# Will this change to a Trainium2 kernel pass its check?

The kernel runs 3 model parts in a row (fastc, vitl, phimoe) on the 8 cores of one Trainium2 chip. It is written with Tile and Bass and kept as a source tree under src/, which a build step joins into one file. The check builds it, runs it in the instruction-level simulator with the race detector on, and compares the outputs with a reference. The source before the change passes.

## The change

~~~diff
--- a/src/common/consts.py
+++ b/src/common/consts.py
@@ -8,20 +8,20 @@
         self.pick = at("pick", [128, 4, WIDE], BF16)
         self.half = at("half", [128, 8], F32)
         self.tops = at("tops", [128, 4, 128], BF16)
-    def make(self, m):
+    def make(self, m, done):
         g, pool = m.nc.gpsimd, m.pool
         pool.wait(pool.did(g.memset(self.ident[:, :], 0.0)))
         first = pool.did(g.affine_select(out=self.ident[:, :], in_=self.ident[:, :], compare_op=ALU.not_equal, fill=1.0, base=0,
                                          pattern=[[-1, 128]], channel_multiplier=1))
-        pool.did(g.memset(self.half[:, :], -0.5))
-        pool.did(g.memset(self.tops[:, :, :], 0.0))
+        done.at(first, self.ident)
+        done.at(pool.did(g.memset(self.half[:, :], -0.5)), self.half)
         pool.wait(pool.did(g.memset(self.pick[:, :, :], 0.0)))
-        pool.did(g.affine_select(out=self.pick[:, :, :], in_=self.pick[:, :, :], compare_op=ALU.not_equal, fill=1.0, base=0,
-                                 pattern=[[-32, 4], [0, WIDE]], channel_multiplier=1))
+        done.at(pool.did(g.affine_select(out=self.pick[:, :, :], in_=self.pick[:, :, :], compare_op=ALU.not_equal, fill=1.0, base=0,
+                                         pattern=[[-32, 4], [0, WIDE]], channel_multiplier=1)), self.pick)
         pool.wait(first)
-        pool.did(g.tensor_scalar(self.minus[:, :], self.ident[:, :], -1.0, None, ALU.mult))
-    def all(self):
-        return [self.ident, self.minus, self.pick, self.half, self.tops]
+        done.at(pool.did(g.tensor_scalar(self.minus[:, :], self.ident[:, :], -1.0, None, ALU.mult)), self.minus, self.ident)
+    def make_rest(self, m, done):
+        done.at(m.pool.did(m.nc.gpsimd.memset(self.tops[:, :, :], 0.0)), self.tops)
 def add_row(m, out, rows, j, n, first=True, last=False):
     return m.nc.tensor.matmul(out, lhsT=m.const.pick[:, j, 0:n], rhs=rows, start=first, stop=last)
 
--- a/src/fastc/start.py
+++ b/src/fastc/start.py
@@ -47,20 +47,21 @@
         load_first(m, f, done)
         load_rest(m, f, done, stream)
     with section(m, "constants") as done:
-        f.norm.clear(m)
-        m.const.make(m)
-        for t in (*(x[:, :] for x in f.norm.xn), f.mix_got[:, :, :]):
-            m.pool.did(nc.gpsimd.memset(t, 0.0))
-        done.pool = [*m.const.all(), f.norm.mv, f.mix_got]
+        cleared = f.norm.clear(m)
+        m.const.make(m, done)
         for x in f.norm.xn:
-            done.at(m.pool.now(), x)
+            done.at(pool.did(nc.gpsimd.memset(x[:, :], 0.0)), x)
+        m.const.make_rest(m, done)
+        done.at(pool.did(nc.gpsimd.memset(f.mix_got[:, :, :], 0.0)), f.mix_got)
+        done.at(cleared, f.norm.mv)
     with section(m, "first_norm") as done:
-        keep_warm(m, 11)
+        act.did(nc.scalar.activation(out=f.rinv[:, 0:1], in_=m.const.half[0:ROWS, 0:1], func=ACT.Silu))
+        done.at(f.early.turn(m, 5), f.early.cols, m.arena.pairs[2])
+        keep_warm(m, 8)
         pe.did(nc.tensor.matmul(m.arena.bank(0)[:, 0:128], lhsT=m.const.ident[:, :], rhs=m.const.ident[:, :], start=True, stop=True))
-        act.did(nc.scalar.activation(out=f.rinv[:, 0:1], in_=m.const.half[0:ROWS, 0:1], func=ACT.Silu))
         for g, t in enumerate(f.norm.norm_both(m, [lambda g=g: (f.xin[:, g, :], None) for g in range(GROUPS)], EPS)):
             done.at(t, f.norm.xn[g])
-        done.pe = [m.const.ident, m.const.pick, m.arena.pairs[0]]
+        done.pe = [f.early.rows, m.const.ident, m.const.pick, m.arena.pairs[0], m.arena.pairs[2]]
         done.act = [m.const.half, f.rinv]
         done.dve = [f.xin, *f.norm.own()]
         done.pool = [m.const.half, f.norm.mv, f.norm.rstd]
@@ -68,12 +69,10 @@
     def __init__(self, m, f):
         self.m, self.f = m, f
     def before(self):
-        m, f = self.m, self.f
-        ticks = [c.turn(m, bank, scaled) for c, bank, scaled in ((f.early, 5, ()), (f.taps, 4, (("taps", 0, 36, 0.5),)))]
-        m.act.wait(ticks[0])
-        m.dve.wait(ticks[1])
+        pass
     def emit(self):
         m, f, nc, dve = self.m, self.f, self.m.nc, self.m.dve
+        dve.wait(f.taps.turn(m, 4, (("taps", 0, 36, 0.5),)))
         for k in range(4):
             for j in range(TAPS):
                 dve.did(nc.vector.tensor_scalar(f.diag[:, k, j, :], m.const.ident[:, :], f.taps("taps", 4 * j + k), None, ALU.mult))
@@ -108,7 +107,7 @@
         act.did(nc.scalar.copy(out=f.trigT[:, :, :].rearrange("p j t -> p (j t)"), in_=m.arena.bank16(1)[:, 0 : 2 * OWN]))
     def last(self, done):
         f, m = self.f, self.m
-        done.pe += [f.early.rows, f.taps.rows, f.late.rows, f.trig]
+        done.pe += [f.taps.rows, f.late.rows, f.trig]
         done.at(self.wqk, f.wqk, f.wq, f.wk)
         done.act += [f.trig, f.angles, f.late.cols, f.trigT, m.arena.pairs[0]]
         done.at(self.made, f.diag, f.taps.cols, m.const.ident, m.const.minus, f.rot, f.qT, f.kT, f.V)
--- a/src/schedule.py
+++ b/src/schedule.py
@@ -24,7 +24,7 @@
 from src.vitl.state import Vitl
 def fastc(m, f, v, h, stream):
     start(m, f, stream)
-    ffn(m, f, f.xin, "f1", f.f1up, f.f1down, Meanwhile(m, f), then_norm(m, f, EPS), 3)
+    ffn(m, f, f.xin, "f1", f.f1up, f.f1down, Meanwhile(m, f), then_norm(m, f, EPS), 5)
     with opened(m, [f.qT[0:64, :], f.kT[0:64, :]], 2) as cc:
         queries_keys(m, f)
         cc.send(*to_heads(f))
~~~

## Review

The diff moves the early column turn into the first_norm section of src/fastc/start.py, splits the constants' releases, and changes the last argument of ffn from 3 to 5. This look reads src/fastc/start.py from its top: which tiles, waits and done lists surround the constants and first_norm sections before the change?

~~~text
$ cat -n src/fastc/start.py | sed -n '1,80p'
1	from src.common.engines import section
2	from src.common.names import ACT, ALU
3	from src.common.stream import hold
4	from src.common.warm import keep_warm
5	from src.fastc.config import EPS, GROUPS, HALO, OWN, ROWS, TAPS
6	def load_first(m, f, done):
7	    nc, x, edge = m.nc, m.ins["fastc_x"], m.tc.alloc_semaphore("in_edges")
8	    in_x = m.tc.alloc_semaphore("in_x")
9	    q, pid, p = nc.sync, m.pid, nc.scalar.partition_id()
10	    for queue, out, first, n in ((q, f.xin[HALO:ROWS, 0, :], pid * OWN, 80), (nc.scalar, f.xin[0:80, 1, :], p * OWN + 80, 80),
11	                                 (q, f.xin[0:HALO, 0, :], ((pid + 7) & 7) * OWN + (OWN - HALO), HALO), (nc.scalar, f.xin[80:ROWS, 1, :], ((p + 1) & 7) * OWN, HALO)):
12	        queue.dma_start(out=out, in_=x[m.ds(first, n), :]).then_inc(in_x, 16)
13	    f.early.load(m, done, nc.scalar)
14	    f.taps.load(m, done, nc.scalar)
15	    table = nc.inline_tensor(m.np.array([[r > 0, r < 7] for r in range(8)], dtype="float32"), name="fc_edges")
16	    q.dma_start(out=f.mask[:, :], in_=table[m.ds(pid, 1), :].to_broadcast([128, 2])).then_inc(edge, 16)
17	    done.more.update({(in_x, 64): [f.xin], (edge, 16): [f.mask]})
18	def load_rest(m, f, done, stream):
19	    q, i = m.nc.sync, m.ins
20	    in_rows, in_angles = (m.tc.alloc_semaphore("in_" + k) for k in ("rows", "angles"))
21	    stream.emit(done, 0, 1)
22	    for k in f.row_at:
23	        m.nc.scalar.dma_start(out=f.row_in(k), in_=i["fastc_" + k][0:512].unsqueeze(0)).then_inc(in_rows, 16)
24	    r = f.late.n - 8
25	    f.late.load(m, done, q, [(f.late.rows[r : r + 8, 64 * c : 64 * c + 64], i["fastc_b_" + k].rearrange("(h e) -> h e", e=64)) for c, k in enumerate("qk")])
26	    for j, k in enumerate(("fastc_cos", "fastc_sin")):
27	        q.dma_start(out=f.angles[:, j, :, :], in_=i[k].rearrange("(g p) n -> p g n", p=80)).then_inc(in_angles, 16)
28	    stream.emit(done, 2, 3)
29	    done.more.update({(in_rows, 16 * len(f.row_at)): [f.rows], (in_angles, 32): [f.angles]})
30	def load_small(m, f, v, h):
31	    with section(m, "load_small") as done:
32	        hold(m, (f.mix_got,))
33	        in_out, q = m.tc.alloc_semaphore("in_out_rows"), m.nc.sync
34	        for k, t in f.bc.items():
35	            q.dma_start(out=t[:, :], in_=m.ins["fastc_" + k].unsqueeze(0).to_broadcast([ROWS, 512])).then_inc(in_out, 16)
36	        done.more[(in_out, 32)] = [*f.bc.values(), f.mix_got]
37	        v.load(m, done)
38	        h.load(m, done)
39	def start(m, f, stream):
40	    nc, pe, act, pool = m.nc, m.pe, m.act, m.pool
41	    with section(m, "zeros") as done:
42	        for t in (f.early.rows[:, :], f.late.rows[:, :], f.rows[:, :, :]):
43	            m.dve.did(nc.vector.memset(t, 0.0))
44	        done.at((m.dve, 1), f.early.rows)
45	        done.dve = [f.rows, f.late.rows]
46	    with section(m, "first_loads") as done:
47	        load_first(m, f, done)
48	        load_rest(m, f, done, stream)
49	    with section(m, "constants") as done:
50	        f.norm.clear(m)
51	        m.const.make(m)
52	        for t in (*(x[:, :] for x in f.norm.xn), f.mix_got[:, :, :]):
53	            m.pool.did(nc.gpsimd.memset(t, 0.0))
54	        done.pool = [*m.const.all(), f.norm.mv, f.mix_got]
55	        for x in f.norm.xn:
56	            done.at(m.pool.now(), x)
57	    with section(m, "first_norm") as done:
58	        keep_warm(m, 11)
59	        pe.did(nc.tensor.matmul(m.arena.bank(0)[:, 0:128], lhsT=m.const.ident[:, :], rhs=m.const.ident[:, :], start=True, stop=True))
60	        act.did(nc.scalar.activation(out=f.rinv[:, 0:1], in_=m.const.half[0:ROWS, 0:1], func=ACT.Silu))
61	        for g, t in enumerate(f.norm.norm_both(m, [lambda g=g: (f.xin[:, g, :], None) for g in range(GROUPS)], EPS)):
62	            done.at(t, f.norm.xn[g])
63	        done.pe = [m.const.ident, m.const.pick, m.arena.pairs[0]]
64	        done.act = [m.const.half, f.rinv]
65	        done.dve = [f.xin, *f.norm.own()]
66	        done.pool = [m.const.half, f.norm.mv, f.norm.rstd]
67	class Meanwhile:
68	    def __init__(self, m, f):
69	        self.m, self.f = m, f
70	    def before(self):
71	        m, f = self.m, self.f
72	        ticks = [c.turn(m, bank, scaled) for c, bank, scaled in ((f.early, 5, ()), (f.taps, 4, (("taps", 0, 36, 0.5),)))]
73	        m.act.wait(ticks[0])
74	        m.dve.wait(ticks[1])
75	    def emit(self):
76	        m, f, nc, dve = self.m, self.f, self.m.nc, self.m.dve
77	        for k in range(4):
78	            for j in range(TAPS):
79	                dve.did(nc.vector.tensor_scalar(f.diag[:, k, j, :], m.const.ident[:, :], f.taps("taps", 4 * j + k), None, ALU.mult))
80	        zero = [dve.did(nc.vector.memset(t, 0.0)) for t in (f.rot[:, :], f.qT[:, :], f.kT[:, :])][-1]
~~~

Lines 70-74 issue both turns and make act wait for the early tick and dve for the taps tick; the change keeps the dve wait and drops the act one. This grep follows turn, norm.clear, own, early and cols from the hunks: where are they defined, and who reads f.early or f.taps?

~~~text
$ grep -rnE 'def turn|def clear|def own|def now|def at\(|def keep_warm|def section|def norm_both|f\.early|f\.taps|def ffn|\.before\(|class Columns|class Norm|Columns\(|def hold' src
src/vitl/project.py:8:def turn_bias(m, v):
src/vitl/state.py:11:        self.cols = Columns(m, "vl", [(k, i["vitl_" + k]) for k in keys])
src/common/warm.py:8:def keep_warm(m, n, bank=0):
src/common/arena.py:10:    def at(self, name, shape, dtype):
src/common/engines.py:17:    def now(self):
src/common/engines.py:22:    def at(self, tick, *tensors):
src/common/engines.py:26:def section(m, name):
src/common/stream.py:4:def hold(m, tensors):
src/common/columns.py:2:class Columns:
src/common/columns.py:19:    def turn(self, m, bank, scaled=(), line=None):
src/common/norms.py:2:class Norm:
src/common/norms.py:11:    def clear(self, m):
src/common/norms.py:30:    def norm_both(self, m, made, eps):
src/common/norms.py:38:    def own(self):
src/phimoe/state.py:9:        self.cols = Columns(m, "ph", [(k, i["phimoe_" + k]) for k in ("g_a", "b_a")], spare=2)
src/fastc/start.py:13:    f.early.load(m, done, nc.scalar)
src/fastc/start.py:14:    f.taps.load(m, done, nc.scalar)
src/fastc/start.py:42:        for t in (f.early.rows[:, :], f.late.rows[:, :], f.rows[:, :, :]):
src/fastc/start.py:44:        done.at((m.dve, 1), f.early.rows)
src/fastc/start.py:72:        ticks = [c.turn(m, bank, scaled) for c, bank, scaled in ((f.early, 5, ()), (f.taps, 4, (("taps", 0, 36, 0.5),)))]
src/fastc/start.py:79:                dve.did(nc.vector.tensor_scalar(f.diag[:, k, j, :], m.const.ident[:, :], f.taps("taps", 4 * j + k), None, ALU.mult))
src/fastc/start.py:111:        done.pe += [f.early.rows, f.taps.rows, f.late.rows, f.trig]
src/fastc/start.py:114:        done.at(self.made, f.diag, f.taps.cols, m.const.ident, m.const.minus, f.rot, f.qT, f.kT, f.V)
src/fastc/final.py:18:def turn_out(m, f, g):
src/fastc/state.py:12:        self.early = Columns(m, "fc_early", [(k, v(k)) for k in KEYS_EARLY])
src/fastc/state.py:13:        self.late = Columns(m, "fc", [(k, v(k)) for k in KEYS], spare=8)
src/fastc/state.py:14:        self.taps = Columns(m, "fc_taps", [("taps", v("taps").rearrange("j f -> (j f)"))])
src/fastc/state.py:56:        return (self.early if key in KEYS_EARLY else self.late)(key, k)
src/fastc/conv.py:58:        def turned_mix(g):
src/fastc/conv.py:83:        def turned_dw(g):
src/fastc/ffn.py:21:def ffn(m, f, x, tag, up, down, meanwhile, tail, warm, now=(0, 1)):
src/fastc/ffn.py:23:    rows, columns = 16 // len(down), f.early if tag == "f1" else f.late
src/fastc/ffn.py:26:        meanwhile.before()
~~~

The grep placed turn at src/common/columns.py:19, clear at src/common/norms.py:11 and ffn at src/fastc/ffn.py:21. This look reads columns.py from that definition: what does turn wait on, which engine copies into cols, and what tick does it return?

~~~text
$ cat -n src/common/columns.py | sed -n '1,45p'
1	from src.common.names import BF16, F32
2	class Columns:
3	    def __init__(self, m, name, vectors, spare=0):
4	        self.at, rows = {}, 0
5	        for key, v in vectors:
6	            self.at[key] = rows
7	            rows += v.shape[0] // 128
8	        rows += spare
9	        assert rows <= 128
10	        self.name, self.vectors, self.n = name, vectors, rows
11	        self.rows = m.arena.at(name + "_rows", [128, 128], BF16)
12	        self.cols = m.arena.at(name + "_cols", [128, rows], F32)
13	    def load(self, m, done, queue, more=()):
14	        moves = [(self.rows[self.at[k] : self.at[k] + v.shape[0] // 128, :], v.rearrange("(k p) -> k p", p=128)) for k, v in self.vectors]
15	        sem = m.tc.alloc_semaphore("in_" + self.name)
16	        for out, src in [*moves, *more]:
17	            queue.dma_start(out=out, in_=src).then_inc(sem, 16)
18	        done.more[(sem, 16 * (len(moves) + len(more)))] = [self.rows]
19	    def turn(self, m, bank, scaled=(), line=None):
20	        out = m.arena.bank16(bank)[:, 0 : self.n]
21	        t = m.pe.did(m.nc.tensor.transpose(out, self.rows[0 : self.n, :], m.const.ident[0 : self.n, 0 : self.n]))
22	        if line is m.act:
23	            m.act.wait(t)
24	            return m.act.did(m.nc.scalar.copy(out=self.cols[:, :], in_=out))
25	        m.dve.wait(t)
26	        t = m.dve.did(m.nc.vector.tensor_copy(out=self.cols[:, :], in_=out))
27	        for key, k, n, factor in scaled:
28	            m.dve.wait(t)
29	            c = self.cols[:, self.at[key] + k : self.at[key] + k + n]
30	            t = m.dve.did(m.nc.vector.tensor_scalar(c, c, factor, None, m.alu.mult))
31	        return t
32	    def __call__(self, key, k=0):
33	        c = self.at[key] + k
34	        return self.cols[:, c : c + 1]
~~~

The grep placed ffn at src/fastc/ffn.py:21, with meanwhile.before() at line 26 and f.early chosen as columns for tag f1 at line 23. This look reads that file: which bank does ffn write, where is keep_warm or warm used, and what does act wait for before it reads the early columns?

~~~text
$ cat -n src/fastc/ffn.py | sed -n '1,75p'
1	from src.common.consts import add_row
2	from src.common.engines import Banks, section
3	from src.common.names import ACT, ALU
4	from src.common.norms import Turner, in_turn
5	from src.common.warm import keep_warm
6	from src.fastc.config import GROUPS, HIDDEN, ROWS
7	def add_bias(m, out, rows, r, n):
8	    return m.nc.tensor.matmul(out, lhsT=rows[:, :], rhs=m.const.ident[:, r : r + 1].to_broadcast([128, n]), start=False, stop=True)
9	def up_tiles(m, f, up, tag, hT, banks):
10	    nc, pe, act, ticks = m.nc, m.pe, m.act, []
11	    for t in range(16):
12	        b, w, c = banks.take(), up[t * len(up) // 16], t * 128 % (HIDDEN // len(up))
13	        ps = m.arena.bank(b)[:, 0 : GROUPS * ROWS].rearrange("p (g t) -> p g t", g=GROUPS)
14	        for i, k in enumerate(in_turn(4)):
15	            pe.wait(hT[0][k], hT[1][k])
16	            last = nc.tensor.matmul(ps, lhsT=w[:, k, c : c + 128], rhs=f.hT[:, :, k, :], start=i == 0, stop=i == 3)
17	        act.wait(pe.did(last))
18	        ticks.append(act.did(nc.scalar.activation(out=f.hid[:, :, t, :], in_=ps, func=ACT.Silu, bias=f.cols(f"b_{tag}up", t))))
19	        banks.give(b, ticks[t])
20	    return ticks
21	def ffn(m, f, x, tag, up, down, meanwhile, tail, warm, now=(0, 1)):
22	    nc, pe, act, s = m.nc, m.pe, m.act, f.norm
23	    rows, columns = 16 // len(down), f.early if tag == "f1" else f.late
24	    row, at = f.row("b_" + tag + "down")
25	    with section(m, "ffn_" + tag) as done:
26	        meanwhile.before()
27	        turner, hT = Turner(m, done, f.hT, ROWS), []
28	        for g in range(GROUPS):
29	            turner.flip(lambda k: s.xn[g][:, 128 * k : 128 * k + 128], 4)
30	            done.at(pe.now(), s.xn[g])
31	            keep_warm(m, 3 if g else warm, 3)
32	            hT.append(turner.scaled(f.hT[:, g, :, :], 4, lambda k: f.cols("g_" + tag, k), lambda k: f.cols("b_" + tag, k), alone=g == 0))
33	        meanwhile.emit()
34	        hid = up_tiles(m, f, up, tag, hT, Banks(m, (0, 1, 2, 3)))
35	        meanwhile.later(hid[1])
36	        done.at(pe.now(), f.hT, m.arena.pairs[0], m.arena.pairs[1])
37	        done.at(act.now(), m.arena.pairs[0], m.arena.pairs[1])
38	        for g in range(GROUPS):
39	            ps = m.arena.bank(4 + g)[0:ROWS, :]
40	            add_row(m, ps, row, at, ROWS)
41	            for k in range(16):
42	                pe.wait(hid[k])
43	                last = nc.tensor.matmul(ps, lhsT=f.hid[:, g, k, :], rhs=down[k // rows][:, k % rows, :], start=False, stop=k == 15)
44	            made = pe.did(last)
45	            if g in now:
46	                join(m, f, done, x, g, made, tail)
47	            if g == 0:
48	                meanwhile.between()
49	        meanwhile.end()
50	        done.pe += [*up, *down, f.rows, m.const.ident, m.const.pick, f.hid, m.arena.pairs[2]]
51	        done.act += [columns.cols, f.hid]
52	        done.dve += [f.x, *s.own(), columns.cols]
53	        done.pool += [s.rstd, s.mv, m.const.half]
54	        meanwhile.last(done)
55	def join(m, f, done, x, g, made, tail):
56	    m.dve.wait(made)
57	    t = m.dve.did(m.nc.vector.scalar_tensor_tensor(f.x[:, g, :], m.arena.bank(4 + g)[0:ROWS, :], 0.5, x[:, g, :], ALU.mult, ALU.add))
58	    done.at(t, m.arena.pairs[2], x.tensor if hasattr(x, "tensor") else x)
59	    tail(done, g, t)
60	def then_norm(m, f, eps):
61	    def tail(done, g, tick):
62	        done.at(f.norm.norm(m, g, f.x[:, g, :], eps, tick), f.norm.xn[g])
63	    return tail
~~~

columns.py 20-31 shows that turn without line copies on dve and returns a dve tick; ffn.py 32 passes f.cols to turner.scaled, and line 18 reads it on act. The reads of early cols in ffn.py now rest on whatever section hands over. This look reads src/common/engines.py: what do done.at, done.more, did, wait and section do?

~~~text
$ cat -n src/common/engines.py | sed -n '1,80p'
1	from contextlib import contextmanager
2	class Line:
3	    def __init__(self, sem, engine):
4	        self.engine, self.sem, self.n, self.seen = engine, sem, 0, {}
5	    def did(self, ins):
6	        ins.then_inc(self.sem, 1)
7	        self.n += 1
8	        return self, self.n
9	    def wait(self, *ticks):
10	        for tick in ticks:
11	            if tick is None:
12	                continue
13	            line, n = tick
14	            if self.seen.get(line, 0) < n:
15	                self.engine.wait_ge(line.sem, n)
16	                self.seen[line] = n
17	    def now(self):
18	        return self, self.n
19	class Done:
20	    def __init__(self):
21	        self.pe, self.act, self.dve, self.pool, self.more = [], [], [], [], {}
22	    def at(self, tick, *tensors):
23	        line, n = tick
24	        self.more.setdefault((line.sem, n), []).extend(tensors)
25	@contextmanager
26	def section(m, name):
27	    lines = {"pe": m.pe, "act": m.act, "dve": m.dve, "pool": m.pool}
28	    for line in lines.values():
29	        line.n, line.seen = 0, {}
30	    done, table = Done(), {}
31	    with m.tc.tile_critical(name=name, done=table):
32	        yield done
33	        for key, line in lines.items():
34	            tensors = getattr(done, key)
35	            assert line.n > 0 or not tensors, (name, key)
36	            if line.n:
37	                table.setdefault((line.sem, line.n), []).extend(whole(t) for t in tensors)
38	        for key, tensors in done.more.items():
39	            table.setdefault(key, []).extend(whole(t) for t in tensors)
40	def whole(t):
41	    return t[(slice(None),) * len(t.shape)]
42	class Banks:
43	    def __init__(self, m, banks):
44	        self.m, self.banks, self.turn, self.free = m, banks, 0, {}
45	    def take(self):
46	        b = self.banks[self.turn % len(self.banks)]
47	        self.turn += 1
48	        self.m.pe.wait(self.free.get(b))
49	        return b
50	    def give(self, b, tick):
51	        self.free[b] = tick
~~~

The diff uses f.norm.clear's return value as a tick and keeps norm_both inside first_norm behind the moved turn; the grep put both in src/common/norms.py, where ffn.py 4 also imports Turner. This look reads that file: what does clear return, which engines run norm_both, and which engine reads the columns in scaled?

~~~text
$ cat -n src/common/norms.py | sed -n '1,80p'
1	from src.common.names import ACT, ALU, BF16, F32
2	class Norm:
3	    def __init__(self, m, name, rows, groups, width, first=0):
4	        self.rows, self.groups, self.width, self.p = rows, groups, width, slice(first, first + rows)
5	        self.parts = max(1, width // 512)
6	        at = m.arena.at
7	        self.stats = at(name + "_stats", [128, groups, self.parts, 6], F32)
8	        self.mv = at(name + "_mv", [128, groups, 2], F32)
9	        self.rstd = at(name + "_rstd", [128, groups], F32)
10	        self.xn = [at(f"{name}_xn{g}", [128, width], BF16) for g in range(groups)]
11	    def clear(self, m):
12	        return m.pool.did(m.nc.gpsimd.memset(self.mv[:, :, :], 1.0))
13	    def part(self, m, g, c, x, ready):
14	        m.dve.wait(ready)
15	        self.last = m.dve.did(m.nc.vector.bn_stats(out=self.stats[self.p, g, c, :], in_=x))
16	    def measure(self, m, g, eps):
17	        nc, dve, pool, p = m.nc, m.dve, m.pool, self.p
18	        dve.wait(self.last)
19	        dve.wait(dve.did(nc.vector.bn_aggr(out=self.mv[p, g, :], in_=self.stats[p, g, :, :])))
20	        pool.wait(dve.did(nc.vector.tensor_scalar(self.mv[p, g, 1:2], self.mv[p, g, 1:2], eps, None, ALU.add)))
21	        return pool.did(nc.gpsimd.tensor_tensor(self.rstd[:, g : g + 1], self.mv[:, g, 1:2], m.const.half[:, 0:1], ALU.pow))
22	    def rows_of(self, g):
23	        return self.mv[self.p, g, 0:1], self.rstd[self.p, g : g + 1]
24	    def apply(self, m, g, x, eps, root=None):
25	        m.dve.wait(root or self.measure(m, g, eps))
26	        return m.dve.did(m.nc.vector.tensor_scalar(self.xn[g][self.p, :], x, *self.rows_of(g), ALU.subtract, ALU.mult))
27	    def norm(self, m, g, x, eps, ready):
28	        self.part(m, g, 0, x, ready)
29	        return self.apply(m, g, x, eps)
30	    def norm_both(self, m, made, eps):
31	        x0, t = made[0]()
32	        self.part(m, 0, 0, x0, t)
33	        root = self.measure(m, 0, eps)
34	        x1, t1 = made[1]()
35	        first = self.apply(m, 0, x0, eps, root)
36	        self.part(m, 1, 0, x1, t1)
37	        return [first, self.apply(m, 1, x1, eps)]
38	    def own(self):
39	        return [self.stats, self.mv, self.rstd]
40	def in_turn(tiles, alone=False):
41	    half = tiles // 2
42	    return list(range(tiles)) if alone else [k for j in range(half) for k in (half + j, j)]
43	class Turner:
44	    def __init__(self, m, done, home, rows, p=None):
45	        self.m, self.done, self.home, self.rows, self.p, self.free = m, done, home, rows, p or slice(0, 128), [None, None]
46	        self.pitch = self.p.stop - self.p.start
47	    def flip(self, src, tiles, xn=None):
48	        m, half, ticks = self.m, tiles // 2, []
49	        for i in range(2):
50	            m.pe.wait(xn, self.free[i])
51	            for j in range(half):
52	                to = m.arena.bank16(6 + i)[:, j * self.pitch : (j + 1) * self.pitch]
53	                t = m.nc.tensor.transpose(to, src(i * half + j), m.const.ident[self.p, self.p])
54	            ticks.append(m.pe.did(t))
55	        self.flipped = ticks
56	        return ticks
57	    def _bank(self, i, half):
58	        return self.m.arena.bank16(6 + i)[:, 0 : half * self.pitch].rearrange("p (k t) -> p k t", t=self.pitch)
59	    def plain(self, out, tiles, cols=None):
60	        m, half, ticks, cols = self.m, tiles // 2, [], cols or slice(0, self.rows)
61	        for i, line in enumerate((m.act, m.dve)):
62	            line.wait(self.flipped[i])
63	            src, dst = self._bank(i, half)[:, :, cols], out[:, i * half : (i + 1) * half, :]
64	            self.free[i] = line.did(m.nc.scalar.copy(out=dst, in_=src) if i == 0 else m.nc.vector.tensor_copy(out=dst, in_=src))
65	            ticks += [self.free[i]] * half
66	            self.done.at(self.free[i], m.arena.pairs[3], self.home)
67	        return ticks
68	    def scaled(self, out, tiles, gain, bias, func=ACT.Identity, alone=False):
69	        m, half, ticks = self.m, tiles // 2, []
70	        for i in range(2):
71	            by_act = i == 0 or alone or func != ACT.Identity
72	            line = m.act if by_act else m.dve
73	            line.wait(self.flipped[i])
74	            for j in range(half):
75	                k, src = i * half + j, self._bank(i, half)[:, j, 0 : self.rows]
76	                if by_act:
77	                    t = m.nc.scalar.activation(out=out[:, k, :], in_=src, func=func, scale=gain(k), bias=bias(k))
78	                else:
79	                    t = m.nc.vector.tensor_scalar(out[:, k, :], src, gain(k), bias(k), ALU.mult, ALU.add)
80	                ticks.append(line.did(t))
~~~

norms.py 12 returns a pool tick from clear, and lines 71-80 with ffn.py 32 show scaled on act for g 0, on dve for the second half of g 1. The moved taps turn thus copies bank 4 on dve after those ticks, and ffn.py 40 overwrites bank 4 by add_row. Hazards: bank 4 overwrite, early cols on act, constants releases. Does emit, later or in-between code in start.py 75-118 make PE wait for a later dve tick?

~~~text
$ cat -n src/fastc/start.py | sed -n '75,118p'
75	    def emit(self):
76	        m, f, nc, dve = self.m, self.f, self.m.nc, self.m.dve
77	        for k in range(4):
78	            for j in range(TAPS):
79	                dve.did(nc.vector.tensor_scalar(f.diag[:, k, j, :], m.const.ident[:, :], f.taps("taps", 4 * j + k), None, ALU.mult))
80	        zero = [dve.did(nc.vector.memset(t, 0.0)) for t in (f.rot[:, :], f.qT[:, :], f.kT[:, :])][-1]
81	        dve.wait(zero)
82	        dve.did(nc.vector.memset(f.kT[64:65, :], 1.0))
83	        dve.did(nc.vector.memset(f.V[:, :, 64:65], 1.0))
84	        for a in (0, 64):
85	            dve.did(nc.vector.tensor_copy(out=f.rot[a : a + 32, a + 32 : a + 64], in_=m.const.ident[a : a + 32, a : a + 32]))
86	            dve.did(nc.vector.tensor_copy(out=f.rot[a + 32 : a + 64, a : a + 32], in_=m.const.minus[a + 32 : a + 64, a + 32 : a + 64]))
87	        self.made = dve.now()
88	    def later(self, tick):
89	        m, f, nc, act = self.m, self.f, self.m.nc, self.m.act
90	        for j in range(2):
91	            for g in range(2):
92	                self.trig = act.did(nc.scalar.copy(out=f.trig[:, j, g, :, :], in_=f.angles[:, j, g, :].unsqueeze(1).to_broadcast([80, 4, 32])))
93	    def between(self):
94	        m, f = self.m, self.f
95	        for c, w in enumerate((f.wq, f.wk)):
96	            self.wqk = m.dve.did(m.nc.vector.tensor_copy(out=f.wqk[:, :, :, c, :], in_=w[:, :, :].rearrange("p k (h c) -> p k h c", c=64)))
97	    def end(self):
98	        m, f, nc, pe, act = self.m, self.f, self.m.nc, self.m.pe, self.m.act
99	        act.wait(f.late.turn(m, 0, line=act))
100	        c = f.late.at["b_pw1"] + 4
101	        act.did(nc.scalar.mul(f.late.cols[:, c : c + 4], f.late.cols[:, c : c + 4], 0.5))
102	        pe.wait(self.trig)
103	        for j in range(2):
104	            ps = m.arena.bank16(1)[:, j * OWN : (j + 1) * OWN]
105	            for g in range(2):
106	                last = nc.tensor.transpose(ps[:, g * 80 : g * 80 + 80], f.trig[:, j, g, :, :].rearrange("p c n -> p (c n)"), m.const.ident[0:80, 0:80])
107	        act.wait(pe.did(last))
108	        act.did(nc.scalar.copy(out=f.trigT[:, :, :].rearrange("p j t -> p (j t)"), in_=m.arena.bank16(1)[:, 0 : 2 * OWN]))
109	    def last(self, done):
110	        f, m = self.f, self.m
111	        done.pe += [f.early.rows, f.taps.rows, f.late.rows, f.trig]
112	        done.at(self.wqk, f.wqk, f.wq, f.wk)
113	        done.act += [f.trig, f.angles, f.late.cols, f.trigT, m.arena.pairs[0]]
114	        done.at(self.made, f.diag, f.taps.cols, m.const.ident, m.const.minus, f.rot, f.qT, f.kT, f.V)
~~~

Lines 75-108 show no PE wait on a dve tick between emit and add_row; the only PE wait there is pe.wait(self.trig), an act tick, in end. The bank 4 hazard stands on start.py and ffn.py. This grep, from "section" and its tile_critical call in engines.py 31, asks where the docs describe the done table, its release per tensor, and how races are detected.

~~~text
$ grep -rnE 'tile_critical|[Rr]ace detector|race_detect|vector clock|happens.before' docs
(library or docs, not printed)
~~~

The grep pointed to docs/trainium-docs/programming-models/02-tile.md lines 118-140 for the done table and to docs/trainium-docs/memories/02-psum.md 206, where two engines that reach the same PSUM bank and the same quadrant without an order are said to raise a conflict. This look reads the Tile page there: who waits for what at section entry and per done entry, so does act wait for the moved early copy?

~~~text
$ cat -n docs/trainium-docs/programming-models/02-tile.md | sed -n '116,180p'
(library or docs, not printed)
~~~

The names that the change touches need their other users: make and all of Consts (src/common/consts.py; make is changed, all is removed). This grep over src/common asks who there calls const.all, who reads tops, and where keep_warm and pairs are defined.

~~~text
$ grep -rnE 'const\.all|\.tops|const\.make|\.pairs =|def bank|matmul\(m\.arena|warm\(m|pairs\[2\]|dve\.did\(|\.ordered' src/common
src/common/warm.py:4:def stay_warm(m, n, free=None):
src/common/warm.py:6:    keep_warm(m, n - 1)
src/common/warm.py:8:def keep_warm(m, n, bank=0):
src/common/arena.py:9:        self.pairs = [nc.alloc_psum_tensor(f"banks{2 * i}{2 * i + 1}", [128, 2, BANK], F32) for i in range(4)]
src/common/arena.py:22:    def bank(self, i):
src/common/arena.py:24:    def bank16(self, i):
src/common/consts.py:10:        self.tops = at("tops", [128, 4, 128], BF16)
src/common/consts.py:17:        pool.did(g.memset(self.tops[:, :, :], 0.0))
src/common/consts.py:24:        return [self.ident, self.minus, self.pick, self.half, self.tops]
src/common/columns.py:26:        t = m.dve.did(m.nc.vector.tensor_copy(out=self.cols[:, :], in_=out))
src/common/columns.py:30:            t = m.dve.did(m.nc.vector.tensor_scalar(c, c, factor, None, m.alu.mult))
src/common/attention.py:6:        self.m, self.scale, self.rinv, self.tops, self.read = m, scale, rinv, tops, {}
src/common/attention.py:26:        top = self.tops[:, tile % 4, 64:65]
src/common/attention.py:29:        t = self.pair_free[p] = dve.did(nc.vector.tensor_reduce(out=top if part is None else part, in_=ps[:, 0:width], axis=AXIS_X, op=ALU.max))
src/common/attention.py:32:            t = dve.did(nc.vector.tensor_reduce(out=top, in_=parts, axis=AXIS_X, op=ALU.max))
src/common/attention.py:40:            last = nc.tensor.matmul(ps[:, 128 * a : 128 * a + 128], lhsT=self.tops[:, tile % 4, :], rhs=self.m.const.minus[:, :], start=True, stop=True)
src/common/attention.py:69:            dve.wait(dve.did(nc.vector.reciprocal(rinv, got[:, :, 64:65])))
src/common/attention.py:70:            self.norm = dve.did(nc.vector.tensor_tensor(out=send, in0=got[:, :, 0:64], in1=rinv.to_broadcast([rows, groups, 64]), op=ALU.mult))
src/common/norms.py:15:        self.last = m.dve.did(m.nc.vector.bn_stats(out=self.stats[self.p, g, c, :], in_=x))
src/common/norms.py:19:        dve.wait(dve.did(nc.vector.bn_aggr(out=self.mv[p, g, :], in_=self.stats[p, g, :, :])))
src/common/norms.py:20:        pool.wait(dve.did(nc.vector.tensor_scalar(self.mv[p, g, 1:2], self.mv[p, g, 1:2], eps, None, ALU.add)))
src/common/norms.py:26:        return m.dve.did(m.nc.vector.tensor_scalar(self.xn[g][self.p, :], x, *self.rows_of(g), ALU.subtract, ALU.mult))
~~~

The Tile page answers the entry question: with a done table, Tile holds an instruction of the body for earlier work on the tensors that it touches (line 153), so act in ffn waits for early cols; between the body's own instructions no wait comes from Tile (line 118). A bank 4 order must thus come from the kernel. This look reads norms.py 66-95: do the ticks that scaled returns include any dve tick made after emit?

~~~text
$ cat -n src/common/norms.py | sed -n '66,95p'
66	            self.done.at(self.free[i], m.arena.pairs[3], self.home)
67	        return ticks
68	    def scaled(self, out, tiles, gain, bias, func=ACT.Identity, alone=False):
69	        m, half, ticks = self.m, tiles // 2, []
70	        for i in range(2):
71	            by_act = i == 0 or alone or func != ACT.Identity
72	            line = m.act if by_act else m.dve
73	            line.wait(self.flipped[i])
74	            for j in range(half):
75	                k, src = i * half + j, self._bank(i, half)[:, j, 0 : self.rows]
76	                if by_act:
77	                    t = m.nc.scalar.activation(out=out[:, k, :], in_=src, func=func, scale=gain(k), bias=bias(k))
78	                else:
79	                    t = m.nc.vector.tensor_scalar(out[:, k, :], src, gain(k), bias(k), ALU.mult, ALU.add)
80	                ticks.append(line.did(t))
81	            self.free[i] = ticks[-1]
82	            self.done.at(ticks[-1], m.arena.pairs[3], self.home)
83	        self.done.at(self.flipped[1], m.arena.pairs[3])
84	        return ticks
~~~

The docs grep pointed to memories/02-psum.md line 206 for PsumBankConflict. Whether the detector counts a read by one engine and a write by another as ordered by waits alone or by simulated time still has to be known. This grep over the library asks where that conflict is defined and described.

~~~text
$ grep -rnE 'PsumBankConflict|detect_race|RaceDetector|race.detector' lib/concourse
(library or docs, not printed)
~~~

norms.py 68-84 show that scaled's ticks are made when it is called, in ffn.py 32, before emit on line 33, so no later dve tick is among them. The library grep placed PsumBankConflict in race_detector.pyi line 44; its ordering rule was not read and stays open. Does the check report unordered accesses to bank 4?

## Verdict

1. The change moves the early turn into first_norm and the taps turn from before (ffn.py 26) into emit (ffn.py 33), and splits the constants' releases.
2. Early columns: act lost its explicit wait. The copy is listed at its dve tick for early.cols and pairs[2]; by the Tile page, lines 151-153, Tile adds act's wait in ffn. Closed. Bank 5 is handed over likewise.
3. Constants: each tile is listed at a pool tick of its own write, ident also at its read; mv at the tick that norms.py 12 returns. Closed for these tiles.
4. Warm count 5 in ffn.py 31 uses bank 3, on PE; where its operands lie was not read, so open but likely harmless.
5. Bank 4: turn has PE transpose into it and dve copy it out (columns.py 21-26). ffn.py 40 lets PE overwrite it by add_row. Before, the copy stood on dve ahead of the g 1 scaled work (norms.py 79), whose ticks PE awaits in ffn.py 15.
6. Now the copy stands behind those ticks. After it, PE waits in ffn.py 15 on the old hT ticks, and bank reuse (line 19) on act ticks; act waits on PE (line 17). start.py 75-92 adds no PE wait on dve. Tile adds none between the body's own instructions.
7. The dve read and PE write of bank 4 are thus unordered, though the copy likely ends earlier in time. This weighs most: a data race.

Forecast: data race.

## The check

~~~text
tile_stack_fastc_vitl_phimoe.py: 39 modules, 1866 lines
E   concourse.bass_interp.WorkerRaceCondition: Worker process crashed during simulation: 1 (exit code 1), 2 (exit code 1), 3 (exit code 1), 4 (exit code 1), 5 (exit code 1), 6 (exit code 1), 7 (exit code 1), 8 (exit code 1)
E   Worker 1 raised bass_rust.PsumBankConflict: PSUM bank conflict (core 0): PE WRITE(banks45) and the earlier DVE READ(banks45) both use PSUM bank 4, partitions 0-31, and nothing orders them: the earlier instruction is DVE instruction #15 and engine PE is only synchronized with DVE instructions through #14. Two engines may not access one 2048-byte PSUM bank within the same 32-partition quadrant at the same time, reads included and whether or not their bytes overlap (here partitions 0-127 on DVE and 0-83 on PE): the bank is one single-ported RAM per partition and the hardware does not arbitrate. On trn2 the NEFF runs to completion and NRT reports TRAINIUM_NC_ERROR_TYPE_PSUM_COLLISION (NRT_EXEC_COMPLETED_WITH_ERR, code 1004), a colliding read can return corrupted data and a colliding Activation or DVE write is mostly dropped; measured for every pairing of a PE write, an Activation read or write and a DVE read or write in one block, clean across quadrants and across banks. Order the two with a semaphore wait, or put them on different banks. (neuron-cc's scheduler fences such pairs, in 
E   Prior Instruction I-442 : DVE TensorCopy wait:S[did_pe]>=2 out=[dt.float32@timed_kernel/fc_taps_cols_108_set:[[36, 128], [1, 36]]] in=[dt.bfloat16@banks45_set:[[2048, 128], [1, 36]]]  update:S[did_dve]++1 layer=timed_kernel
E   Current Instruction I-608 :  PE Matmult wait:S[in_rows]>=96 out=[dt.float32@banks45_set:[[1024, 84], [1, 512]]] in=[dt.bfloat16@timed_kernel/fc_bias_rows_109_set:[[1024, 128], [1, 512]], dt.bfloat16@timed_kernel/pick_96_set:[[672, 128], [1, 84]]] start_tensor_calc=True stop_tensor_calc=False tile_size=(128, 128) tile_position=(0, 0)  layer=timed_kernel
E   Prior READ AP: PhysicalAccessPattern(ap=[[2048, 128], [1, 36]], offset=0, dtype=dt.bfloat16, dynamic_ap_info=None, memref='banks45', memsetref='banks45_set', shape_register=None, bass_ap=None)
E   Current WRITE AP: PhysicalAccessPattern(ap=[[1024, 84], [1, 512]], offset=0, dtype=dt.float32, dynamic_ap_info=None, memref='banks45', memsetref='banks45_set', shape_register=None, bass_ap=None)
E   Prior Instruction Traceback:
E     File "test_sim_stack_fastc_vitl_phimoe.py", line 1161, in test_tile_stack_fastc_vitl_phimoe
E       _rtest()
E     File "test_sim_stack_fastc_vitl_phimoe.py", line 867, in test_tile_stack_fastc_vitl_phimoe
E       _ret = tile_stack_fastc_vitl_phimoe_kernel(tc, ins, outs)
E     File "src/main.py:12, in tile_stack_fastc_vitl_phimoe_kernel
E       schedule__run(common_machine__Machine(tc, ins, outs))
E     File "src/schedule.py:102, in schedule__run
E       schedule__fastc(m, f, v, h, stream)
E     File "src/schedule.py:27, in schedule__fastc
E       fastc_ffn__ffn(m, f, f.xin, "f1", f.f1up, f.f1down, fastc_start__Meanwhile(m, f), fastc_ffn__then_norm(m, f, fastc_config__EPS), 5)
E     File "src/fastc/ffn.py:33, in fastc_ffn__ffn
E       meanwhile.emit()
E     File "src/fastc/start.py:75, in emit
E       dve.wait(f.taps.turn(m, 4, (("taps", 0, 36, 0.5),)))
E     File "src/common/columns.py:26, in turn
E       t = m.dve.did(m.nc.vector.tensor_copy(out=self.cols[:, :], in_=out))
E   Current Instruction Traceback:
E     File "test_sim_stack_fastc_vitl_phimoe.py", line 1161, in test_tile_stack_fastc_vitl_phimoe
E       _rtest()
E     File "test_sim_stack_fastc_vitl_phimoe.py", line 867, in test_tile_stack_fastc_vitl_phimoe
E       _ret = tile_stack_fastc_vitl_phimoe_kernel(tc, ins, outs)
E     File "src/main.py:12, in tile_stack_fastc_vitl_phimoe_kernel
E       schedule__run(common_machine__Machine(tc, ins, outs))
E     File "src/schedule.py:102, in schedule__run
E       schedule__fastc(m, f, v, h, stream)
E     File "src/schedule.py:27, in schedule__fastc
E       fastc_ffn__ffn(m, f, f.xin, "f1", f.f1up, f.f1down, fastc_start__Meanwhile(m, f), fastc_ffn__then_norm(m, f, fastc_config__EPS), 5)
E     File "src/fastc/ffn.py:40, in fastc_ffn__ffn
E       common_consts__add_row(m, ps, row, at, fastc_config__ROWS)
E     File "src/common/consts.py:26, in common_consts__add_row
E       return m.nc.tensor.matmul(out, lhsT=m.const.pick[:, j, 0:n], rhs=rows, start=first, stop=last)
E   (The other workers' errors are in this exception's `raised`, and on stderr.)
1 failed
~~~

## Finding the cause

The run answers the open ordering question: PE is synchronized with DVE through #14, the copy at columns.py 26 is #15, and PE's matmul at ffn.py 40 writes bank 4. This look reads the changed start.py around emit and later: on which lines can the taps tick be kept, and PE made to wait for it, before ffn.py 40?

~~~text
$ cat -n src/fastc/start.py | sed -n '67,115p'
67	        done.pool = [m.const.half, f.norm.mv, f.norm.rstd]
68	class Meanwhile:
69	    def __init__(self, m, f):
70	        self.m, self.f = m, f
71	    def before(self):
72	        pass
73	    def emit(self):
74	        m, f, nc, dve = self.m, self.f, self.m.nc, self.m.dve
75	        dve.wait(f.taps.turn(m, 4, (("taps", 0, 36, 0.5),)))
76	        for k in range(4):
77	            for j in range(TAPS):
78	                dve.did(nc.vector.tensor_scalar(f.diag[:, k, j, :], m.const.ident[:, :], f.taps("taps", 4 * j + k), None, ALU.mult))
79	        zero = [dve.did(nc.vector.memset(t, 0.0)) for t in (f.rot[:, :], f.qT[:, :], f.kT[:, :])][-1]
80	        dve.wait(zero)
81	        dve.did(nc.vector.memset(f.kT[64:65, :], 1.0))
82	        dve.did(nc.vector.memset(f.V[:, :, 64:65], 1.0))
83	        for a in (0, 64):
84	            dve.did(nc.vector.tensor_copy(out=f.rot[a : a + 32, a + 32 : a + 64], in_=m.const.ident[a : a + 32, a : a + 32]))
85	            dve.did(nc.vector.tensor_copy(out=f.rot[a + 32 : a + 64, a : a + 32], in_=m.const.minus[a + 32 : a + 64, a + 32 : a + 64]))
86	        self.made = dve.now()
87	    def later(self, tick):
88	        m, f, nc, act = self.m, self.f, self.m.nc, self.m.act
89	        for j in range(2):
90	            for g in range(2):
91	                self.trig = act.did(nc.scalar.copy(out=f.trig[:, j, g, :, :], in_=f.angles[:, j, g, :].unsqueeze(1).to_broadcast([80, 4, 32])))
92	    def between(self):
93	        m, f = self.m, self.f
94	        for c, w in enumerate((f.wq, f.wk)):
95	            self.wqk = m.dve.did(m.nc.vector.tensor_copy(out=f.wqk[:, :, :, c, :], in_=w[:, :, :].rearrange("p k (h c) -> p k h c", c=64)))
96	    def end(self):
97	        m, f, nc, pe, act = self.m, self.f, self.m.nc, self.m.pe, self.m.act
98	        act.wait(f.late.turn(m, 0, line=act))
99	        c = f.late.at["b_pw1"] + 4
100	        act.did(nc.scalar.mul(f.late.cols[:, c : c + 4], f.late.cols[:, c : c + 4], 0.5))
101	        pe.wait(self.trig)
102	        for j in range(2):
103	            ps = m.arena.bank16(1)[:, j * OWN : (j + 1) * OWN]
104	            for g in range(2):
105	                last = nc.tensor.transpose(ps[:, g * 80 : g * 80 + 80], f.trig[:, j, g, :, :].rearrange("p c n -> p (c n)"), m.const.ident[0:80, 0:80])
106	        act.wait(pe.did(last))
107	        act.did(nc.scalar.copy(out=f.trigT[:, :, :].rearrange("p j t -> p (j t)"), in_=m.arena.bank16(1)[:, 0 : 2 * OWN]))
108	    def last(self, done):
109	        f, m = self.f, self.m
110	        done.pe += [f.taps.rows, f.late.rows, f.trig]
111	        done.at(self.wqk, f.wqk, f.wq, f.wk)
112	        done.act += [f.trig, f.angles, f.late.cols, f.trigT, m.arena.pairs[0]]
113	        done.at(self.made, f.diag, f.taps.cols, m.const.ident, m.const.minus, f.rot, f.qT, f.kT, f.V)
~~~

Lines 73-75 show the taps tick consumed by dve alone, and lines 87-91 show that later gives PE no wait; ffn.py 35 calls later after up_tiles and before the add_row of line 40. So the tick can be kept in emit and awaited by PE in later. Does this order the two accesses to bank 4, and does the rest of the check pass?

The message names PSUM bank 4: the DVE read is instruction #15, the tensor_copy of columns.py 26 called from start.py 75, and the PE write is add_row at ffn.py 40. PE is synchronized with DVE through #14. The change moved the taps turn from before (ffn.py 26) to emit (ffn.py 33). Earlier the copy stood on dve ahead of the second half of the g 1 scaled work (norms.py 79), and PE's wait for those ticks at ffn.py 15 covered it. Now the copy comes behind those ticks. In up_tiles PE waits on hT and act ticks, and later (start.py 87-91) adds no PE wait, so nothing orders add_row's write behind the copy.

~~~diff
--- a/src/fastc/start.py
+++ b/src/fastc/start.py
@@ -72,7 +72,8 @@
         pass
     def emit(self):
         m, f, nc, dve = self.m, self.f, self.m.nc, self.m.dve
-        dve.wait(f.taps.turn(m, 4, (("taps", 0, 36, 0.5),)))
+        self.turned = f.taps.turn(m, 4, (("taps", 0, 36, 0.5),))
+        dve.wait(self.turned)
         for k in range(4):
             for j in range(TAPS):
                 dve.did(nc.vector.tensor_scalar(f.diag[:, k, j, :], m.const.ident[:, :], f.taps("taps", 4 * j + k), None, ALU.mult))
@@ -86,6 +87,7 @@
         self.made = dve.now()
     def later(self, tick):
         m, f, nc, act = self.m, self.f, self.m.nc, self.m.act
+        m.pe.wait(self.turned)
         for j in range(2):
             for g in range(2):
                 self.trig = act.did(nc.scalar.copy(out=f.trig[:, j, g, :, :], in_=f.angles[:, j, g, :].unsqueeze(1).to_broadcast([80, 4, 32])))
~~~

The wait stands on PE after up_tiles and ahead of add_row, and the tick follows the bank 4 copy on dve, so the conflict should vanish. The tick needs only PE's earlier transpose and earlier dve work, so no cycle is expected. The check likely passes.

~~~text
tile_stack_fastc_vitl_phimoe.py: 39 modules, 1868 lines
Relative error of output 0 in the simulator: 3.694e-03
Relative error of output 1 in the simulator: 4.543e-03
Relative error of output 2 in the simulator: 5.692e-03
1 passed
~~~

The fix was run again with one part left out at a time (lines of the changed kernel):
- src/fastc/start.py:75: needed; without it: E   AttributeError: 'fastc_start__Meanwhile' object has no attribute 'turned'
- src/fastc/start.py:89: needed; without it: E   concourse.bass_interp.WorkerRaceCondition: Worker process crashed during simulation: 1 (exit code 1), 2 (exit code 1), 3 (exit code 1), 4 (exit code 1), 5 (exit code 1), 6 (exit code 1), 7 (exit c

## Why

The change moves the taps turn from `before` to `emit` in src/fastc/start.py. Its transpose writes PSUM bank 4 (tensor `banks45`), and columns.py 26 copies the result out on DVE. In the changed kernel that copy follows the DVE ticks of `scaled` for g 1, which PE awaits at ffn.py 15, and PE waited for no later DVE tick before `add_row` wrote bank 4 at ffn.py 40. The run raised `PsumBankConflict`: the copy is DVE instruction #15, and PE was synchronized through #14. With the tick kept in `emit` and `m.pe.wait(self.turned)` added in `later`, the check passed; with that wait left out, a `WorkerRaceCondition` returned.

In these versions, the write of bank 4 by `add_row` passed where PE had first waited for a DVE tick after the taps copy, and failed where its last awaited DVE tick came before that copy.

Read before the verdict: src/fastc/start.py:1-80, src/common/columns.py:1-45, src/fastc/ffn.py:1-75, src/common/engines.py:1-80, src/common/norms.py:1-80, src/fastc/start.py:75-118, docs/trainium-docs/programming-models/02-tile.md:116-180, src/common/norms.py:66-95.
